# Will this change to a Trainium2 kernel pass its check?

The kernel runs 3 model parts in a row (pythia, phi, minicpm) on the 8 cores of one Trainium2 chip. It is written with Tile and Bass and kept as a source tree under src/, which a build step joins into one file. The check builds it, runs it in the instruction-level simulator with the race detector on, and compares the outputs with a reference. The source before the change passes.

## The change

~~~diff
--- a/src/main.py
+++ b/src/main.py
@@ -18,7 +18,7 @@
     "minicpm.cache phi.down",
     "phi.second minicpm.prepare phi.second",
     "phi.third minicpm.turn phi.third minicpm.ask phi.third minicpm.ask phi.third",
-    "minicpm.keys phi.third minicpm.keys phi.third minicpm.keys phi.third phi.out0 phi.third minicpm.keys",
+    "minicpm.keys phi.third minicpm.keys phi.third minicpm.keys phi.out0 minicpm.keys",
     "minicpm.score",
     "minicpm.context",
     "minicpm.mix phi.last minicpm.mix phi.last minicpm.mix",
--- a/src/minicpm/loads.py
+++ b/src/minicpm/loads.py
@@ -20,10 +20,10 @@
 def rope_keys(k, pair):
     source = k.ins["rot_past"][2 * pair : 2 * pair + 2].rearrange("b (p t) r -> (b p) (t r)", t=32)
     return load(k.rot[pair], (k.rot[pair][:].rearrange("p t r -> p (t r)"), source))
-def gate_up(k, n):
+def gate_up(k, n, row_bytes=None):
     flat = lambda tile, j: tile[:, j].rearrange("p t n -> p (t n)")
     pieces = lambda t, a, b: [(flat(t, j), long_rows(k, name, FL, a, b)) for j, name in enumerate(("w_gate", "w_up"))]
-    return GATE_UP.loads(k.wg, pieces, [n], ROW_BYTES)
+    return GATE_UP.loads(k.wg, pieces, [n], row_bytes)
 def w_down(k, n):
     pieces = lambda t, a, b: [(t[:].rearrange("p t n -> p (t n)"), long_rows(k, "w_down", D, a, b, slice(0, KT_F * P)))]
     return DOWN.loads(k.wd, pieces, [n], ROW_BYTES)
@@ -37,12 +37,12 @@
     return [latents(k, i)]
 def output_weights(k):
     flat = lambda ap: ap.rearrange("p k h e -> p k (h e)")
-    w_uv = load(k.wuv, (flat(k.wuv[:]), flat(k.ins["w_uv"].rearrange("(p k) h e -> p k h e", p=P))), row=ROW_BYTES)
+    w_uv = load(k.wuv, (flat(k.wuv[:]), flat(k.ins["w_uv"].rearrange("(p k) h e -> p k h e", p=P))))
     rows = k.ins["w_o"].rearrange("(j q c) n -> q j (c n)", j=4, c=5)
     w_o = load(k.wo, (k.wo[:].rearrange("p j c n -> p j (c n)"), rows))
     return [w_uv, w_o]
 def late(k):
-    return [*gate_up(k, 1), *gate_up(k, 2), *gate_up(k, 3)]
+    return [*gate_up(k, 1), *gate_up(k, 2), *gate_up(k, 3, ROW_BYTES)]
 def last(k):
     rest = load(k.wdr, (k.wdr[:], k.ins["w_down"][KT_F * P :, :]), row=ROW_BYTES)
     tiles = k.ins["w_down"][0 : KT_F * P, :].rearrange("(p t) n -> p t n", p=P)
--- a/src/phi/down.py
+++ b/src/phi/down.py
@@ -119,11 +119,12 @@
     transpose_p(k, 1, 1, "a")
     yield
     mix_values(k, 1)
+    open_down(k, 1, second)
+    each(0, 6, second)
     transpose_mix(k, 1, "a")
-    yield
+    each(6, JT, second)
     close_chunks(k, first)
-    yield
-    whole_chunks(k, second)
+    close_chunks(k, second)
 def close_chunks(k, chunks):
     mixed(k, 1, chunks)
     for c in chunks:
--- a/src/phi/plan.py
+++ b/src/phi/plan.py
@@ -77,7 +77,7 @@
     "probs": ((6, 7), (6, 7)),
     "mix": (3, 6),
     "turned_mix": (6, 7),
-    "down": ((0, 1, 2, 4, 5), (4, 5, 6, 5, 1)),
+    "down": ((0, 1, 2, 4, 5), (4, 5, 3, 5, 1)),
     "ahead": 2,
 }
 
~~~

## Review

The change itself touches main.py, loads.py, down.py and plan.py. This read asks what close_chunks, each and whole_chunks do in src/phi/down.py after line 80, and which functions follow them.

~~~text
$ cat -n src/phi/down.py | sed -n '81,160p'
81	    each(7)
82	    for chunks in PAIRED:
83	        for c in chunks:
84	            hidden(k, 0, c, 8, JT)
85	        mixed(k, 0, chunks)
86	        for c in chunks:
87	            take_out(k, 0, c, "va"[c % 2])
88	    send_ahead(k)
89	def second(k):
90	    project_qk(k, 1, *range(4))
91	    hand_ahead(k)
92	    send_partial(k, 0)
93	    project_qk(k, 1, 4)
94	    yield
95	    finish_qk(k, 1)
96	    project_v(k, 1, 0, 20)
97	    finish_v(k, 1)
98	    k.xch.settle()
99	    k.xch.close()
100	def third(k):
101	    k.xch.open([k.recv[1][:], *(y[:] for y in k.y), *k.heir.receives()], FLOWS + k.heir.FLOWS)
102	    first, second, *_ = PAIRED
103	    each = lambda j0, j1, chunks: [hidden(k, 1, c, j0, j1) for c in chunks]
104	    yield
105	    open_down(k, 1, first)
106	    each(0, 1, first)
107	    yield
108	    transpose_qk(k, 1)
109	    k.act.preload_act_table_set("exp_and_others")
110	    yield
111	    each(1, 3, first)
112	    scores(k, 1)
113	    for pair in range(2):
114	        row_max(k, 1, pair)
115	        exponentiate(k, 1, pair)
116	    each(3, JT, first)
117	    yield
118	    transpose_p(k, 1, 0, "v")
119	    transpose_p(k, 1, 1, "a")
120	    yield
121	    mix_values(k, 1)
122	    transpose_mix(k, 1, "a")
123	    yield
124	    close_chunks(k, first)
125	    yield
126	    whole_chunks(k, second)
127	def close_chunks(k, chunks):
128	    mixed(k, 1, chunks)
129	    for c in chunks:
130	        take_out(k, 1, c, "va"[c % 2])
131	def whole_chunks(k, chunks, banks=None):
132	    open_down(k, 1, chunks, banks)
133	    for c in chunks:
134	        hidden(k, 1, c, 0, JT)
135	    close_chunks(k, chunks)
136	def last(k):
137	    *_, one, other = PAIRED
138	    whole_chunks(k, one, k.heir.banks)
139	    yield
140	    whole_chunks(k, other, k.heir.banks)
141	    send_partial(k, 1)
~~~

The change removes two resumptions of phi.third from the schedule. This read asks what order src/main.py drives the generators in and where phi.last stands.

~~~text
$ cat -n src/main.py | sed -n '1,80p'
1	from src.common.program import run, shards_of
2	from src.minicpm.layer import MiniCPM
3	from src.phi.layer import Phi
4	from src.pythia.layer import Pythia
5	LAYERS = (Pythia, Phi, MiniCPM)
6	TIMELINE = (
7	    "pythia.head",
8	    "pythia.two",
9	    "pythia.up",
10	    "pythia.rest phi.fetch",
11	    "phi.hand pythia.down0 phi.early0 pythia.down0 phi.early0 pythia.down0 pythia.down0",
12	    "pythia.down1 phi.early1 pythia.down1 phi.early1 pythia.down1 phi.early1 pythia.down1",
13	    "pythia.down2 phi.early2 pythia.down2 pythia.down2 pythia.down2",
14	    "pythia.down3 phi.early3 pythia.down3 pythia.down3 phi.early3" + " pythia.down3" * 5,
15	    "phi.begin pythia.stores phi.lift pythia.last",
16	    "phi.up pythia.last_stores pythia.end",
17	    "phi.qkv minicpm.hand minicpm.fetch",
18	    "minicpm.cache phi.down",
19	    "phi.second minicpm.prepare phi.second",
20	    "phi.third minicpm.turn phi.third minicpm.ask phi.third minicpm.ask phi.third",
21	    "minicpm.keys phi.third minicpm.keys phi.third minicpm.keys phi.third phi.out0 phi.third minicpm.keys",
22	    "minicpm.score",
23	    "minicpm.context",
24	    "minicpm.mix phi.last minicpm.mix phi.last minicpm.mix",
25	    "minicpm.ffn phi.stores minicpm.ffn phi.out1 minicpm.ffn phi.stores minicpm.ffn phi.end",
26	)
27	def input_shard_spec():
28	    return shards_of(LAYERS)
29	def tile_stack_pythia_phi_minicpm_kernel(tc, ins, outs):
30	    run(tc, LAYERS, TIMELINE, ins, outs)
~~~

src/main.py line 21 loses two phi.third entries and down.py loses the yields at 123 and 125, so segments and entries both fall by two. A hazard to test is bank 3 shared with minicpm. What are PAIRED, HALF and CHUNKS?

~~~text
$ cat -n src/phi/config.py | sed -n '1,70p'
1	from src.common.base import BANK, CORES, D, KD, P, shards
2	from src.common.stream import Chunks
3	T = 256
4	TT = T // P
5	KC = 4
6	KS = KD // KC
7	DC = P * KC
8	HEADS = 32
9	HL = HEADS // CORES
10	E = 80
11	ROT = 16
12	NL = HL * E
13	FL = 10240 // CORES
14	JT = FL // P
15	CW = BANK
16	CHUNKS = D // CW
17	PAIRED = ((0, 1), (2,), (3,), (4,))
18	CUT = 3 * CW
19	REST = NL - 2 * P
20	MIXED = 3
21	HALF = (slice(0, REST), slice(REST, P))
22	AHEAD = P // CORES
23	ROWS = ("b_q", "b_k", "b_v", "b_o", "b_down")
24	SCALE = 0.111803399
25	UP = Chunks(*((t, t + 1) for t in range(4)), *((t, t + 2) for t in range(4, KD, 2)))
26	UP_EARLY = 9
27	EARLY = ((0, 2), (2, 5), (5, 6), (6, 8))
28	DOWN_EARLY = 6
29	QKV = Chunks.every(KC, KD)
30	SHARDS = shards(
31	    columns=("w_q", "w_k", "w_v", "w_up"), rows=("w_down", "w_o"),
32	    entries=("b_q", "b_k", "b_v", "b_o", "b_up", "b_down"),
33	)
34	AHEAD_FLOWS = 3
35	FLOWS = 1 + TT
36	WARM = {"up": 3}
~~~

PAIRED in config.py line 17 makes first chunks 0 and 1 and second chunk 2, so the plan.py edit moves chunk 2 of token tile 1 from bank 6 to bank 3. The bank numbers are in plan.py, yet the meaning of a bank call is not shown. This grep asks where src defines bank and uses banks and ROW_BYTES or the row parameter.

~~~text
$ grep -rnE 'def (bank|bank_number|load|loads|held|long_rows)\b|BANKS|\.banks|ROW_BYTES|row_bytes|\brow=' src
src/pythia/layer.py:15:    TILES, BANKS, SHARDS, WARM = plan.TILES, plan.BANKS, config.SHARDS, config.WARM
src/pythia/plan.py:67:BANKS = {
src/common/report.py:7:    plans = {"shared": (constants.TILES, {})} | {layer.NAME: (layer.TILES, layer.BANKS) for layer in LAYERS}
src/common/arena.py:21:def held(shape, life, dtype=BF16, bufs=1):
src/common/arena.py:61:    def bank_number(self, owner, purpose, at):
src/common/arena.py:66:    def bank(self, owner, purpose, at, shape, dtype):
src/common/arena.py:98:    def bank(self, purpose, shape, dtype=F32, at=None):
src/common/arena.py:100:    def bank_number(self, purpose, at=None):
src/common/stream.py:10:def load(tiles, *pieces, row=None):
src/common/stream.py:51:    def loads(self, tiles, pieces, which=None, row=None):
src/common/stream.py:53:        return [load(tiles[n], *pieces(tiles[n], *self.cuts[n]), row=row) for n in which]
src/common/program.py:9:        plans = {"shared": (constants.TILES, {})} | {layer.NAME: (layer.TILES, layer.BANKS) for layer in layers}
src/phi/down.py:138:    whole_chunks(k, one, k.heir.banks)
src/phi/down.py:140:    whole_chunks(k, other, k.heir.banks)
src/phi/layer.py:22:    TILES, BANKS, SHARDS, WARM = plan.TILES, plan.BANKS, config.SHARDS, config.WARM
src/phi/plan.py:67:BANKS = {
src/build.py:158:def load(name):
src/minicpm/config.py:34:ROW_BYTES = 2048
src/minicpm/layer.py:20:    TILES, BANKS, SHARDS, WARM = plan.TILES, plan.BANKS, config.SHARDS, config.WARM
src/minicpm/layer.py:27:        self.banks = [self.bank("whole", [P, BANK], at=n) for n in range(8)]
src/minicpm/layer.py:28:        self.banks16 = [b[:].bitcast(BF16) for b in self.banks]
src/minicpm/layer.py:32:        return self.banks[self.bank_number(purpose, at)][:]
src/minicpm/layer.py:34:        return self.banks16[self.bank_number(purpose, at)]
src/minicpm/plan.py:90:BANKS = {
src/minicpm/cache.py:36:        banks = [k.banks[k.bank_number("staging", [i, half, g])] for g in range(2)]
src/minicpm/loads.py:3:from src.minicpm.config import C, DOWN, FL, GATE_UP, KT_F, Q, QW, ROW_BYTES, ROW_COS, ROW_GC, ROW_SIN
src/minicpm/loads.py:13:def long_rows(k, name, width, a, b, rows=slice(None)):
src/minicpm/loads.py:19:    return load(k.lat[i], (k.lat[i][:].rearrange("p t c -> p (t c)"), source), row=ROW_BYTES)
src/minicpm/loads.py:26:    return GATE_UP.loads(k.wg, pieces, [n], ROW_BYTES)
src/minicpm/loads.py:29:    return DOWN.loads(k.wd, pieces, [n], ROW_BYTES)
src/minicpm/loads.py:40:    w_uv = load(k.wuv, (flat(k.wuv[:]), flat(k.ins["w_uv"].rearrange("(p k) h e -> p k h e", p=P))), row=ROW_BYTES)
src/minicpm/loads.py:47:    rest = load(k.wdr, (k.wdr[:], k.ins["w_down"][KT_F * P :, :]), row=ROW_BYTES)
~~~

The grep pointed to common/arena.py lines 21 to 100. How are tiles and banks placed?

~~~text
$ cat -n src/common/arena.py | sed -n '1,80p'
1	from itertools import count, takewhile
2	from typing import NamedTuple
3	from src.common.base import BF16, F32, P
4	from src.common.packing import pack
5	SBUF_BYTES = 207 * 1024
6	BANK_BYTES = 2048
7	ALIGN = 32
8	WIDTH = {BF16: 2, F32: 4}
9	class Held(NamedTuple):
10	    shape: tuple
11	    first: str
12	    last: str
13	    dtype: object
14	    bufs: int
15	    @property
16	    def bytes(self):
17	        n = WIDTH[self.dtype]
18	        for width in self.shape[1:]:
19	            n *= width
20	        return -(-n // ALIGN) * ALIGN * self.bufs
21	def held(shape, life, dtype=BF16, bufs=1):
22	    stages = life.split()
23	    return Held(tuple(shape), stages[0], stages[-1], dtype, bufs)
24	def lives(plans, timeline):
25	    begin, steps = {}, {}
26	    for n, stages in enumerate(timeline):
27	        for stage in stages.split():
28	            begin.setdefault(stage, n)
29	            steps[stage] = n
30	    staged = {stage.split(".")[0] for stage in steps}
31	    out = {}
32	    for owner, (tiles, _) in plans.items():
33	        for name, tile in tiles.items():
34	            ends = (0, len(timeline))
35	            if owner in staged:
36	                ends = begin[f"{owner}.{tile.first}"], steps[f"{owner}.{tile.last}"]
37	            assert ends[0] <= ends[1], f"{owner}.{name} ends before it begins"
38	            out[owner, name] = (tile.bytes, *ends)
39	    return out
40	class Arena:
41	    def __init__(self, ctx, tc, plans, timeline):
42	        self.plans, self.timeline, self.step, self.keys = plans, timeline, 0, {}
43	        self.lives = lives(plans, timeline)
44	        self.at = pack(self.lives, SBUF_BYTES)
45	        self.sbuf = ctx.enter_context(tc.sbuf_pool(name="arena", bufs=1))
46	        self.psum = ctx.enter_context(tc.psum_pool(name="banks", bufs=1))
47	    def check(self, owner, name):
48	        _, first, last = self.lives[owner, name]
49	        assert first <= self.step <= last, f"{owner}.{name} is used in '{self.timeline[self.step]}', outside its life"
50	    def check_view(self, view):
51	        self.check(*self.keys[view.tensor.name])
52	    def tile(self, owner, name):
53	        held, label = self.plans[owner][0][name], f"{owner}_{name}"
54	        at = self.at[owner, name]
55	        tile = self.sbuf.tile(list(held.shape), held.dtype, name=label, tag=label, bufs=held.bufs, offset=at)
56	        self.keys[tile[:].tensor.name] = owner, name
57	        return tile
58	    def finish(self):
59	        unused = set(self.lives) - set(self.keys.values())
60	        assert not unused, f"tiles that nothing names: {sorted(unused)}"
61	    def bank_number(self, owner, purpose, at):
62	        n = self.plans[owner][1][purpose]
63	        for key in at if isinstance(at, list) else [] if at is None else [at]:
64	            n = n[key]
65	        return n
66	    def bank(self, owner, purpose, at, shape, dtype):
67	        n = self.bank_number(owner, purpose, at)
68	        return self.psum.tile(shape, dtype, name=f"{owner}_{purpose}_b{n}", offset=n * BANK_BYTES)
69	class Series:
70	    def __init__(self, scope, name, n):
71	        self.scope, self.name, self.n = scope, name, n
72	    def __len__(self):
73	        return self.n
74	    def __getitem__(self, i):
75	        if not 0 <= i < self.n:
76	            raise IndexError(f"{self.name}{i}")
77	        return getattr(self.scope, f"{self.name}{i}")
78	class Scope:
79	    def __init__(self, arena, owner, outer=None):
80	        self._arena, self._owner, self._outer, self._placed = arena, owner, outer, {}
~~~

The grep showed minicpm/layer.py line 27 taking eight whole banks. This read asks where those banks are taken and how minicpm steps consume them.

~~~text
$ cat -n src/minicpm/layer.py | sed -n '1,80p'
1	from src.common.base import BANK, BF16, P
2	from src.common.layer import Layer
3	from src.minicpm import config, plan
4	from src.minicpm.attention import context_stage, score
5	from src.minicpm.constants import pad_w_q
6	from src.minicpm.ffn import ffn
7	from src.minicpm.front import ask, keys, prepare, turn_x
8	from src.minicpm.loads import cache as cache_loads, query_weights, vectors, w_q
9	from src.minicpm.mix import mix
10	def hand(k):
11	    pad_w_q(k, 0)
12	    k.stream.run("minicpm_queries", query_weights(k))
13	def fetch(k):
14	    pad_w_q(k, 1)
15	    k.stream.run("minicpm_vectors", [*vectors(k), *w_q(k, 1)])
16	def cache(k):
17	    k.stream.run("minicpm_cache0", cache_loads(k, 0))
18	class MiniCPM(Layer):
19	    NAME = "minicpm"
20	    TILES, BANKS, SHARDS, WARM = plan.TILES, plan.BANKS, config.SHARDS, config.WARM
21	    FLOWS = config.FLOWS
22	    STAGES = {
23	        "hand": hand, "fetch": fetch, "cache": cache, "prepare": prepare, "turn": turn_x, "ask": ask, "keys": keys,
24	        "score": score, "context": context_stage, "mix": mix, "ffn": ffn,
25	    }
26	    def start(self):
27	        self.banks = [self.bank("whole", [P, BANK], at=n) for n in range(8)]
28	        self.banks16 = [b[:].bitcast(BF16) for b in self.banks]
29	    def receives(self):
30	        return [t[:] for t in (self.qrecv, self.kvrecv, self.mrecv, self.x2t, self.precv, self.orow)]
31	    def whole(self, purpose, at=None):
32	        return self.banks[self.bank_number(purpose, at)][:]
33	    def whole16(self, purpose, at=None):
34	        return self.banks16[self.bank_number(purpose, at)]
35	    def wait(self, name, moving=None):
36	        return self.idle(self.whole("wait", name), name, moving)
~~~

The minicpm plan holds its own BANKS from line 90 by the grep. This read asks which minicpm purposes use bank 3 and which tiles live during keys.

~~~text
$ cat -n src/minicpm/plan.py | sed -n '30,108p'
30	    "cs": held([P, 2], "prepare", F32),
31	    "nsin": held([P, 1], "prepare", F32),
32	    "m7": held([B, 2], "prepare", F32),
33	    "x": held([B, D], "hand turn"),
34	    "xs": held([B, NL], "hand mix"),
35	    "xt": held([P, KD, B], "turn ask"),
36	    "sqjunk": held([B, D], "turn"),
37	    "ssum": held([B, 1], "turn", F32),
38	    "ra": held([B, 1], "turn ask", F32),
39	    "rab": held([B, HQ], "turn ask", F32),
40	    "rat": held([HQ, B], "ask", F32),
41	    "wukt": held([HE, HL, 2, P], "prepare ask"),
42	    "qt": held([HQ, HL * B], "ask"),
43	    "qsend": held([B, HL * ROW], "ask ffn"),
44	    "kvsend": held([B, KV], "ask ffn"),
45	    "qrecv": held([B, HL * ROW], "turn score"),
46	    "kvrecv": held([B, KV], "turn keys"),
47	    "nrow": held([B, KV], "keys", F32),
48	    "nturn": held([B, ROT], "keys", F32),
49	    "dexp": held([B, CORES, KV], "keys"),
50	    "junk": held([P, C], "keys"),
51	    "ssq": held([P, 2], "keys", F32),
52	    "rst": held([P, 2], "keys score", F32),
53	    "nlat": held([P, 2, C + ROT], "keys context"),
54	    "ncol": held([P, 2, 6], "score"),
55	    "snew": held([P, 2], "score context", F32),
56	    "qe": held([P, 2, BL, 64], "prepare score"),
57	    "qr": held([P, BL, 64], "prepare score"),
58	    **{f"kt{i}": held([P, ST, P, 2], "keys score" if i < 2 else "score") for i in range(BL)},
59	    "rott": held([P, BL * 4, P], "keys score"),
60	    "pm": held([P, 8, P, 2], "score context"),
61	    **{f"ptw{i}": held([P, 2, 8, H, 2], "context") for i in range(2)},
62	    **{f"mx{i}": held([P, 4], "score context", F32) for i in range(2)},
63	    **{f"m4{i}": held([P, 1], "score context", F32) for i in range(2)},
64	    **{f"nb{i}": held([P, 1], "score context", F32) for i in range(2)},
65	    **{f"sums{i}": held([P, 5], "score context", F32) for i in range(2)},
66	    **{f"total{i}": held([P, 1], "context", F32) for i in range(2)},
67	    **{f"rs{i}": held([P, 1], "context", F32) for i in range(2)},
68	    **{f"rsb{i}": held([P, 2, H], "context", F32) for i in range(2)},
69	    **{f"dg{i}": held([P, 2, H], "context") for i in range(2)},
70	    "ctxt": held([P, 2, BL, H], "context mix"),
71	    "mixrow": held([P, 640], "mix ffn"),
72	    "mrecv": held([P, 640], "turn mix"),
73	    "mixt": held([P, 5, 4, B], "mix"),
74	    "part": held([P, NL], "mix ffn"),
75	    "x2s": held([B, KD, B], "mix ffn"),
76	    "x2t": held([P, KD, B], "turn ffn"),
77	    "h2t": held([P, KD, B], "ffn"),
78	    "sq2": held([P, KD, B], "ffn"),
79	    "sqs": held([P, B], "ffn"),
80	    "r2": held([P, 1], "ffn", F32),
81	    "gz": held([P, 224], "mix ffn", F32),
82	    "hid": held([P, 224], "ffn"),
83	    "hidt": held([P, KT_F, B], "ffn"),
84	    "hidr": held([REM, B], "ffn"),
85	    "psend": held([P, CORES, NB], "ffn"),
86	    "precv": held([P, CORES, NB], "turn ffn"),
87	    "fin": held([P, NB], "ffn"),
88	    "orow": held([B, D], "turn ffn"),
89	}
90	BANKS = {
91	    "whole": (0, 1, 2, 3, 4, 5, 6, 7),
92	    "wait": {
93	        "queries": 2, "rope scores": 2, "third keys": 6, "third rest": 4, "fourth keys": 6, "reciprocals": 3, "context": 2,
94	        "mix": 2, "x2": 0, "activation": 2,
95	        "hid": 2, "shares": 0,
96	    },
97	    "x": (0, 1),
98	    "rows": 0,
99	    "rms": 0,
100	    "w_uk": (1, 2),
101	    "new": 1,
102	    "queries": 2,
103	    "absorbed": (0, 1),
104	    "rope": 3,
105	    "keys": (0, 5),
106	    "staging": (((2, 3), (0, 1)), ((2, 3), (0, 1)), ((4, 5), (6, 7)), ((4, 5), (6, 7))),
107	    "position": (6, 7),
108	    "columns": 7,
~~~

Minicpm lists staging at banks 2, 3 and others and rope at bank 3, and takes whole banks in start at layer.py line 27. arena.py line 68 places a fresh tile per bank call. This read asks how src/common/program.py walks the TIMELINE entries and advances the step.

~~~text
$ cat -n src/common/program.py | sed -n '1,80p'
1	from contextlib import ExitStack
2	from inspect import isgenerator
3	from itertools import pairwise
4	from src.common import constants
5	from src.common.arena import Arena
6	from src.common.layer import Core
7	class Program:
8	    def __init__(self, ctx, tc, layers, timeline, ins, outs):
9	        plans = {"shared": (constants.TILES, {})} | {layer.NAME: (layer.TILES, layer.BANKS) for layer in layers}
10	        self.timeline, self.arena = timeline, Arena(ctx, tc, plans, timeline)
11	        core = Core(tc, self.arena)
12	        self.layers = [layer(core, inputs_of(layer.NAME, ins), out) for layer, out in zip(layers, outs)]
13	        for one, next_one in pairwise(self.layers):
14	            one.heir = next_one
15	        ctx.enter_context(tc.manual_schedule())
16	    def run(self):
17	        by_name, pieces = {k.NAME: k for k in self.layers}, {}
18	        for step, stages in enumerate(self.timeline):
19	            self.arena.step = step
20	            for stage in stages.split():
21	                if stage not in pieces:
22	                    owner, name = stage.split(".")
23	                    pieces[stage] = by_name[owner].STAGES[name](by_name[owner])
24	                if isgenerator(pieces[stage]):
25	                    pieces[stage] = next(pieces[stage], None) or pieces[stage]
26	        for stage, rest in pieces.items():
27	            assert not isgenerator(rest) or next(rest, "done") == "done", f"pieces of {stage} that the timeline lacks"
28	        self.arena.finish()
29	def inputs_of(layer, ins):
30	    return {name.removeprefix(f"{layer}_"): v for name, v in ins.items() if name.startswith(f"{layer}_")}
31	def shards_of(layers):
32	    return {f"{layer.NAME}_{name}": axes for layer in layers for name, axes in layer.SHARDS.items()}
33	def run(tc, layers, timeline, ins, outs):
34	    with ExitStack() as ctx:
35	        Program(ctx, tc, layers, timeline, ins, outs).run()
~~~

program.py line 15 sets a manual schedule. plan.py lists the purposes rope, staging and keys but not the order of their use. This read asks where the keys generator in src/minicpm/front.py yields and which functions it calls before each yield.

~~~text
$ cat -n src/minicpm/front.py | sed -n '81,160p'
81	    absorb_w_uk(k)
82	    send_queries(k)
83	def keys(k):
84	    k.stream.run("minicpm_more_cache", cache(k, 3))
85	    rot_transposes(k, 0)
86	    rot_evacuations(k, 0, "va")
87	    yield
88	    early_latents(k, 0)
89	    new_latent_rows(k)
90	    yield
91	    early_latents(k, 1)
92	    yield
93	    new_latent(k)
94	    rot_transposes(k, 1)
~~~

The grep pointed to src/minicpm/cache.py line 36 for the staging banks. This read asks in which order staging halves are filled and copied out.

~~~text
$ cat -n src/minicpm/cache.py | sed -n '1,80p'
1	from src.common import pipeline
2	from src.common.base import ACT, ALU, CORES, F32, P
3	from src.common.norm import inverse_rms
4	from src.common.pe import turn
5	from src.common.softmax import exponentials
6	from src.minicpm.config import B, C, EPS, H, KV, ROT, SCALE
7	def rot_transposes(k, pair):
8	    slots = lambda n: k.rot[pair][:, 4 * n : 4 * n + 4, :].rearrange("p t r -> p (t r)")
9	    turn(k, [(k.whole16("keys", pair)[:, P * n : P * n + P], slots(n)) for n in range(8)])
10	def rot_evacuations(k, pair, engines):
11	    src = k.whole16("keys", pair).rearrange("p (u n i s) -> p u i n s", u=2, n=4, i=2)
12	    dst = k.rott[:, 8 * pair : 8 * pair + 8, :].rearrange("p (i n) (s u) -> p u i n s", i=2, u=2)
13	    for u in range(2):
14	        k.copy(engines[u], dst[:, u], src[:, u])
15	def _half(half):
16	    return [4 * n + 2 * half + j for n in range(4) for j in range(2)]
17	def lat_transposes(k, i, half):
18	    for n, t in enumerate(_half(half)):
19	        words = k.lat[i][:, t, :].bitcast(F32)
20	        for g in range(2):
21	            rows, out = slice(64 * g, 64 * g + 64), k.whole("staging", [i, half, g])
22	            last = k.tr(out[:, 64 * n : 64 * n + 64], words[rows, :], k.identf[rows, rows])
23	    return last
24	def lat_evacuation(k, i, half, g, letter):
25	    words = k.kt[i][:].rearrange("w t p k -> w t (p k)").bitcast(F32)
26	    dst = words.rearrange("w (n h j) p -> w h n j p", h=2, j=2)[:, half]
27	    src = k.whole("staging", [i, half, g]).rearrange("w (n j s) -> w n j s", j=2, s=64)
28	    return k.copy(letter, dst[:, :, :, 64 * g : 64 * g + 64], src)
29	def latents(k, i, half, engines):
30	    lat_transposes(k, i, half)
31	    for g, letter in enumerate(engines):
32	        lat_evacuation(k, i, half, g, letter)
33	def early_latents(k, i):
34	    def step(half):
35	        drain = lambda g, letter: (k.engine(letter), lambda: lat_evacuation(k, i, half, g, letter))
36	        banks = [k.banks[k.bank_number("staging", [i, half, g])] for g in range(2)]
37	        return lambda: lat_transposes(k, i, half), [drain(g, letter) for g, letter in enumerate("va")], banks
38	    steps = [step(half) for half in range(2)]
39	    pipeline.run(k, f"early_latents{i}", steps, len(steps), whole=[k.kt[i], k.lat[i], k.identf])
40	def new_latent_rows(k):
41	    raw, rope, spread = k.kvrecv, KV - ROT, [B, CORES, KV]
42	    k.mul("p", k.nrow[:], raw[:], k.cm[:])
43	    k.mul("p", k.nturn[:, 0:16], raw[:, rope + 16 : KV], k.sm[:, 0:16])
44	    k.mul("p", k.nturn[:, 16:32], raw[:, rope : rope + 16], k.sm[:, 16:32])
45	    k.add("p", k.nrow[:, rope:], k.nrow[:, rope:], k.nturn[:])
46	    ranks = k.ranks[:].unsqueeze(2).to_broadcast(spread)
47	    k.mul("p", k.dexp[:], k.nrow[:].unsqueeze(1).to_broadcast(spread), ranks)
48	def new_latent(k):
49	    rows = [k.whole("position", pair)[:, 0 : C + ROT] for pair in range(2)]
50	    for pair in range(2):
51	        sel = k.sel[:, 2 * pair : 2 * pair + 2, :].rearrange("q s m -> q (s m)")
52	        k.mm(rows[pair], sel, k.dexp[:].rearrange("q r j -> q (r j)"), start=True)
53	    for pair in range(2):
54	        k.act.activation(k.junk[:], rows[pair][:, 0:C], ACT.Square, accum_out=k.ssq[:, pair : pair + 1])
55	    inverse_rms(k, k.rst[:], k.ssq[:], C, EPS)
56	    for pair in range(2):
57	        k.copy("a", k.nlat[:, pair, C:], rows[pair][:, C:])
58	def new_latent_values(k):
59	    for pair in range(2):
60	        row, rms = k.whole("position", pair)[:, 0:C], k.rst[:, pair : pair + 1]
61	        k.dve.scalar_tensor_tensor(k.nlat[:, pair, 0:C], row, rms, k.gcb[:], ALU.mult, ALU.mult)
62	def new_latent_columns(k):
63	    columns = k.whole("columns")[:, 384:396]
64	    for pair in range(2):
65	        for n, cols in enumerate((slice(0, C, 2), slice(1, C, 2), slice(C + ROT - P, C + ROT))):
66	            out = columns[:, 6 * pair + 2 * n : 6 * pair + 2 * n + 2]
67	            k.mm(out, k.nlat[:, pair, cols], k.ident[:, 0:P:64], start=pair == 0 and n == 0)
68	    k.copy("v", k.ncol[:].rearrange("p a b -> p (a b)"), columns)
69	def new_scores(k):
70	    out = k.whole("columns")
71	    for s in range(2):
72	        rows = slice(64 * s, 64 * s + 64)
73	        for pair in range(2):
74	            for n in range(2):
75	                col = k.ncol[:, pair, 2 * n + s : 2 * n + s + 1]
76	                k.mm(out[rows, pair : pair + 1], k.qe[:, n, 2 * pair + s, :], col, start=pair == 0 and n == 0)
77	    for s in range(2):
78	        rows = slice(64 * s, 64 * s + 64)
79	        for pair in range(2):
80	            k.mm(out[rows, pair : pair + 1], k.qr[96:P, 2 * pair + s, :], k.ncol[96:P, pair, 4 + s : 5 + s])
~~~

On src/main.py line 21 chunk 2 now uses bank 3 between early_latents(0), whose staging half 0 uses banks 2 and 3, and early_latents(1). How does Tile order a fresh offset tile against another tile on the same bank?

~~~text
$ grep -rnE 'tile_critical|offset=|overlap|done=|manual_schedule' docs
(library or docs, not printed)
~~~

The grep pointed to docs 02-tile.md line 48, where overlapping offset tiles are allowed and Tile adds waits. Bank 3 would go whole3, phi chunk 2, whole3 again. This grep asks which pages describe the deadlock report and tiles written again after another tile took the bytes.

~~~text
$ grep -rnE 'Deadlock detected|last use|releases? (a|the|its|each)|released|earlier tile|written again|write.* again' docs/trainium-docs/programming-models
(library or docs, not printed)
~~~

The page grep pointed to 02-tile.md line 206: in a region of manual order, the build ends in a deadlock when the slot wanted by one instruction can be freed only by another that was written after it for that engine. Does bank 3's order whole3, chunk 2, whole3 stop the build?

## Verdict

1. Chunk 2 of token tile 1 moves from bank 6 to bank 3 (plan.py 80), opens before transpose_mix, and third ends before the third minicpm.keys.
2. Segments and entries both fall from eight to six, so program.py 26-27 is met.
3. Inside phi the banks stay apart: first chunks 4 and 5, mix 6, turned_mix 7, chunk 2 in 3.
4. Bank 3 across layers: minicpm's whole3 is one tile made in start (layer.py 27). early_latents(0) writes it as staging half 0. Chunk 2 then takes a fresh tile there through k.bank, because third passes no heir banks. After it early_latents(1) writes whole3 again on PE.
5. Before, bank 6 carried phi tiles first, and new_latent (position 6) used whole6 later. last() uses heir.banks.
6. 02-tile.md 48: before a tile placed with offset= is first written, Tile waits for the final use of every tile written before it on those bytes. whole3's later uses stand behind that write on PE, in manual order (program.py 15; page line 206). This is likely a cycle. Whether Tile might split whole3's life was not read and stays open; deadlock weighs most.

Forecast: deadlock.

## The check

~~~text
tile_stack_pythia_phi_minicpm.py: 47 modules, 2845 lines
E   concourse.bass_interp.DeadlockException: Deadlock detected!
E   Tile phi_down_b3_8724 (needed by I-8725, InstMatmult from src/common/layer.py:23) is waiting for a slot of tag 'offset=6144 bytes=2048 bufs=1 align_bytes=32' of pool 'banks' (bufs=1); all of that tag's slots are held by minicpm_whole_b3_103.
E   If the tiles on a line above must be live at the same time, raise bufs= for their tag or give some of them another tag.
E   If tiles on the same bytes must be live at the same time, give one of them other bytes, for example with offset= or a larger ring window.
Core 0 deadlocked waiting for tile slot phi_down_b3_8724 (space=PSUM, bytes=262144, tag=Some("offset=6144 bytes=2048 bufs=1 align_bytes=32_banks_98")) in I-8725
(cores stuck: [0]; every core's waits and its program are in check.log)
1 failed
~~~

## Finding the cause

The run answered the question left open in step 6: bank 3's order stops the build, with phi_down_b3_8724 waiting on minicpm_whole_b3_103 at offset 6144. last() already opens its chunks on heir banks (down.py lines 138 and 140 before the change). Does opening chunk 2 on that same whole bank remove the slot wait?

Tile phi_down_b3_8724 waits for the slot at offset 6144, which minicpm_whole_b3_103 holds. MiniCPM.start (layer.py 27) makes whole3 once. absorb_w_uk writes it in the second ask, and early_latents(0) in the second keys segment uses it for staging. The changed plan.py line 80 moves chunk 2 of token tile 1 from bank 6 to bank 3, and open_down(k, 1, second) passes no banks, so it makes a fresh tile there. Its first matmul needs whole3 released, but early_latents(1) uses whole3 later in the manual order, behind that matmul on PE. Neither can go first. Accumulating chunk 2 in whole3 itself, as last() does with k.heir.banks, needs no second slot.

~~~diff
--- a/src/phi/down.py
+++ b/src/phi/down.py
@@ -119,7 +119,7 @@
     transpose_p(k, 1, 1, "a")
     yield
     mix_values(k, 1)
-    open_down(k, 1, second)
+    open_down(k, 1, second, k.heir.banks)
     each(0, 6, second)
     transpose_mix(k, 1, "a")
     each(6, JT, second)
~~~

The build likely gets past the slot wait and the check likely passes: chunk 2 then shares the whole3 tensor with staging, so Tile orders its first matmul behind the staging copies and early_latents(1) behind take_out.

~~~text
tile_stack_pythia_phi_minicpm.py: 47 modules, 2845 lines
Relative error of output 0 in the simulator: 3.905e-03
Relative error of output 1 in the simulator: 5.795e-03
Relative error of output 2 in the simulator: 7.276e-03
1 passed
~~~

## Why

The change moved chunk 2 of token tile 1 from bank 6 to bank 3 (src/phi/plan.py), where open_down made a fresh tile. minicpm_whole_b3, made once in MiniCPM.start, is used by early_latents(0) before chunk 2 and by early_latents(1) after it. By 02-tile.md, the first write of a tile placed with offset= waits for the final use of tiles written earlier on its bytes. That final use stood behind chunk 2's first matmul in the manual order. The build stopped with phi_down_b3_8724 waiting for the slot held by minicpm_whole_b3_103. With only k.heir.banks added to that open_down call, the check passed.

To carry away: in these runs a fresh phi tile between two uses of minicpm's whole bank 3 failed, while chunk 2 in bank 6 in the old order, or in whole bank 3 itself in the new one, held.

Read before the verdict: src/phi/down.py:81-160, src/main.py:1-80, src/phi/config.py:1-70, src/common/arena.py:1-80, src/minicpm/layer.py:1-80, src/minicpm/plan.py:30-108, src/common/program.py:1-80, src/minicpm/front.py:81-160, src/minicpm/cache.py:1-80.
